# Will this change to a Trainium2 kernel pass its check?

The kernel runs 3 model parts in a row (starcoder3, gmlpb, pe) on the 8 cores of one Trainium2 chip. It is written with Tile and Bass and kept as a source tree under src/, which a build step joins into one file. The check builds it, runs it in the instruction-level simulator with the race detector on, and compares the outputs with a reference. The source before the change passes.

## The change

~~~diff
--- a/src/schedule.py
+++ b/src/schedule.py
@@ -22,7 +22,8 @@
     k.rest = Rest(k, GAPS)
     setup.identity(k)
     layer.first_loads(k)
-    layer.attention(k, layer.queries(k))
+    layer.queries(k)
+    layer.attention(k)
     layer.mlp(k)
     low = gm_layer.run(k)
     pe_layer.run(k, [low])
--- a/src/starcoder3/config.py
+++ b/src/starcoder3/config.py
@@ -9,6 +9,7 @@
 PIECES = KT // PIECE
 COLS = WIDTH // 512
 ROWS = 16 * TILES
+SENDS, HALF = 2, KT // 2
 class Chunk:
     def __init__(self, name, first, n, sends=PIECES):
         self.name, self.first, self.n, self.sends = name, first, n, sends
--- a/src/starcoder3/kv.py
+++ b/src/starcoder3/kv.py
@@ -1,37 +1,33 @@
 from src.common.flip import flip
-from src.starcoder3.config import CHUNKS, KT, P, PIECE, ROWS, TILES
+from src.common.order import section
+from src.starcoder3.config import CHUNKS, HALF, KT, P, PIECE, ROWS, TILES
 PSUM, TURNED = 6, 7
-def products(k, g):
+def run(k):
     m = k.mem
-    psum = k.bank(PSUM)[:, 0 : 4 * ROWS].rearrange("q (w t) -> q w t", w=4)
-    if g == 0:
+    with section(k, "sc_kv"):
+        psum = k.bank(PSUM)[:, 0 : 4 * ROWS].rearrange("q (w t) -> q w t", w=4)
         which = m["ident"][0:4, 0:4].unsqueeze(2).to_broadcast([4, 4, ROWS])
         k.pe.matmul(psum, m["sc_bias_kv"][:], which, start=True, stop=False)
-    for j in range(PIECE):
-        for w in range(4):
-            weights = m[f"sc_w{'kv'[w // 2]}{g}"][:, j, P * (w % 2) : P * (w % 2) + P]
-            for c in CHUNKS:
-                out, own = psum[:, w, 16 * c.first : 16 * c.first + c.rows], m[f"sc_h1{c.name}_own{g}"]
-                last = (PIECE * g + j, w, c) == (KT - 1, 3, CHUNKS[-1])
-                product = k.pe.matmul(out, weights, own[:, j, :], start=False, stop=last)
-    return k.PE.mark(product)
-def values(k, product):
-    m, psum = k.mem, k.bank(PSUM)[:, 0 : 4 * ROWS].rearrange("q (w t) -> q w t", w=4)
-    k.DVE.wait(product)
-    copied = k.DVE.mark(k.dve.tensor_copy(m["sc_v_own"][:], psum[:, 2:4, :]))
-    k.ACT.wait(copied)
-    dup = m["sc_k_dup"][:].rearrange("q (g n) t -> q g n t", g=2)
-    done = k.ACT.mark(k.act.copy(dup, psum[:, 0:2, :].unsqueeze(2).to_broadcast([128, 2, 4, ROWS])))
-    k.over(done, "sc_k_dup", PSUM)
-    return copied
-def turn(k, copied):
-    m = k.mem
-    k.PE.wait(copied)
-    view, turned = flip(k, TURNED, [m["sc_v_own"][:, g, :] for g in range(2)], m["ident"][:], P)
-    k.DVE.wait(turned)
-    dup = m["sc_v_dup"][:].rearrange("r (g n) d -> r g n d", g=2)
-    done = k.DVE.mark(k.dve.tensor_copy(dup, view[0:ROWS].unsqueeze(2).to_broadcast([ROWS, 2, 4, P])))
-    k.over(done, "sc_v_dup", TURNED)
+        for kt in range(KT):
+            for w in range(4):
+                weights = m[f"sc_w{'kv'[w // 2]}{kt // PIECE}"][:, kt % PIECE, P * (w % 2) : P * (w % 2) + P]
+                for c in CHUNKS:
+                    out, own = psum[:, w, 16 * c.first : 16 * c.first + c.rows], m[f"sc_h1{c.name}_own{kt // HALF}"]
+                    last = (kt, w, c) == (KT - 1, 3, CHUNKS[-1])
+                    product = k.pe.matmul(out, weights, own[:, kt % HALF, :], start=False, stop=last)
+        product = k.PE.mark(product)
+        k.DVE.wait(product)
+        copied = k.DVE.mark(k.dve.tensor_copy(m["sc_v_own"][:], psum[:, 2:4, :]))
+        k.PE.wait(copied)
+        view, turned = flip(k, TURNED, [m["sc_v_own"][:, g, :] for g in range(2)], m["ident"][:], P)
+        k.ACT.wait(copied)
+        dup = m["sc_k_dup"][:].rearrange("q (g n) t -> q g n t", g=2)
+        done = k.ACT.mark(k.act.copy(dup, psum[:, 0:2, :].unsqueeze(2).to_broadcast([128, 2, 4, ROWS])))
+        k.over(done, "sc_k_dup", PSUM)
+        k.DVE.wait(turned)
+        dup = m["sc_v_dup"][:].rearrange("r (g n) d -> r g n d", g=2)
+        done = k.DVE.mark(k.dve.tensor_copy(dup, view[0:ROWS].unsqueeze(2).to_broadcast([ROWS, 2, 4, P])))
+        k.over(done, "sc_v_dup", TURNED)
 def send(k, meet):
     m = k.mem
     own = m["sc_v_dup"][:].rearrange("r s d -> r (s d)").rearrange_multi_partition("(t p) f -> t p f", t=TILES)
--- a/src/starcoder3/layer.py
+++ b/src/starcoder3/layer.py
@@ -12,20 +12,19 @@
 from src.gmlpb.config import OWN as GM_OWN
 from src.pe import loads as pe_loads
 from src.starcoder3 import attend, down, kv, ln1, loads, q, residual, up
-from src.starcoder3.config import A, B, C, CHUNKS, COLS, M, PIECES, TILES, UP_BLOCKS
+from src.starcoder3.config import A, B, C, CHUNKS, COLS, M, PIECES, SENDS, TILES, UP_BLOCKS
 def first_loads(k):
     k.stream.send(loads.rows(k))
     k.side_stream.send([loads.affine(k)])
-    k.stream.send([loads.w_q(k, g) for g in range(4)])
-    k.stream.send([load for g in range(4) for load in loads.w_kv(k, g)], max_dma_last_dim=768)
+    k.stream.send([load for g in range(4) for load in loads.w_kv(k, g)], max_dma_last_dim=1536)
+    k.stream.send([loads.w_q(k, g) for g in range(4)], max_dma_last_dim=2304)
 def other_vectors(k):
     name, dmas = k.vec.loads(1, gm_loads.vectors(k) + pe_loads.vectors(k))
     dmas += k.vec.own_loads(1, gm_loads.own_vectors(k), GM_BLOCKS, GM_OWN)
     k.stream.send([(name, dmas)] + gm_loads.biases(k))
 def queries(k):
-    m, made = k.mem, q.Queries(k)
-    woven = attend.Woven(k, made)
-    outs = [m[f"sc_h1{c.name}{g}"][:] for c in CHUNKS for g in range(PIECES)] + [m["sc_k_raw"][:], m["sc_v"][:]]
+    m = k.mem
+    outs = [m[f"sc_h1{c.name}{g}"][:] for c in CHUNKS for g in range(SENDS)] + [m["sc_k_raw"][:], m["sc_v"][:]]
     with meeting(k, outs, phases=1) as meet:
         setup.matrices(k)
         table(k, ACT.Exp)
@@ -34,26 +33,22 @@
         k.side_stream.send([loads.bias_kv(k), loads.vectors(k), loads.rotation(k)])
         ln1.run(k)
         ln1.send(k, meet, A)
-        ln1.send(k, meet, B, range(2))
+        kv.run(k)
+        kv.send(k, meet)
+        ln1.send(k, meet, B)
         ln1.vectors(k)
         ln1.tables(k)
-        with section(k, "sc_qA"):
-            made.first(woven.att)
-        kv.send(k, meet)
-        ln1.send(k, meet, B, range(2, PIECES))
-        later_loads(k)
-        woven.run("sc_att0", 5, lambda: made.second(woven.att), spare=5)
-    return woven
-def later_loads(k):
-    k.stream.hold([f"sc_h1B{PIECES - 2}"])
+    k.stream.hold(["sc_h1B0"])
     k.stream.send([loads.w_o(k, h) for h in range(3)] + loads.residual(k))
     k.stream.send([loads.w_up(k, g) for g in range(2)])
     other_vectors(k)
     k.stream.send([loads.w_up(k, g) for g in range(2, PIECES)], max_dma_last_dim=768)
     setup.wide_matrices(k)
-def attention(k, woven):
-    m = k.mem
+def attention(k):
+    queries = q.Queries(k)
+    m, woven = k.mem, attend.Woven(k, queries)
     outs = [m[f"sc_recv{t}"][:] for t in range(TILES)] + [m[f"sc_h2{c.name}{i}"][:] for c in (A, M) for i in range(c.sends)]
+    woven.run("sc_att0", 5, lambda: queries.run(woven.att), spare=5)
     with meeting(k, outs, phases=3) as meet:
         woven.run("sc_att0b", 3, spare=3)
         attend.send(k, meet, 0)
--- a/src/starcoder3/ln1.py
+++ b/src/starcoder3/ln1.py
@@ -3,7 +3,7 @@
 from src.common.norm_rows import center_scale, row_stats
 from src.common.order import Ring, section
 from src.common.setup import turn_vectors
-from src.starcoder3.config import A, B, P, PIECE, PIECES, SCALE, TILES, TOKENS, block, piece
+from src.starcoder3.config import A, B, P, PIECE, PIECES, SCALE, SENDS, TILES, TOKENS, block, piece
 def run(k):
     m = k.mem
     with section(k, "sc_stats"):
@@ -15,10 +15,10 @@
         for g in range(PIECES):
             if g + 1 < PIECES:
                 turned.append(turn(k, g + 1))
-            k.over(evacuate(k, A, g, *turned[g]), f"sc_h1A_own{g}")
+            k.over(evacuate(k, A, g, *turned[g]), f"sc_h1A_own{g // SENDS}")
         for g in range(PIECES):
             last = evacuate(k, B, g, *turned[g])
-            k.over(last, f"sc_h1B_own{g}")
+            k.over(last, f"sc_h1B_own{g // SENDS}")
         k.over(last, *BANKS["first_norm"])
 def turn(k, g):
     m, n = k.mem, piece(k.mem["sc_n"][:], g)
@@ -29,7 +29,8 @@
     in_ = view.rearrange("q n (p t) -> q n t p", t=TILES)[:, :, chunk.first : chunk.first + chunk.n, :]
     temp = k.mem["sc_temp1"][:, 0 : PIECE * chunk.rows].rearrange("q (n t p) -> q n t p", n=PIECE, p=16)
     k.DVE.wait(turned)
-    out = k.mem[f"sc_h1{chunk.name}_own{g}"][:].rearrange("q n (t p) -> q n t p", p=16)
+    own = k.mem[f"sc_h1{chunk.name}_own{g // SENDS}"][:, PIECE * (g % SENDS) : PIECE * (g % SENDS + 1), :]
+    out = own.rearrange("q n (t p) -> q n t p", p=16)
     return affine(k, out, in_, k.affine("g_a", tiles), k.affine("b_a", tiles), temp)[1]
 def affine_columns(k):
     with section(k, "sc_affine"):
@@ -41,9 +42,9 @@
 def vectors(k):
     with section(k, "sc_vectors"):
         turn_vectors(k, 0, 5, scaled=[("sc_b_q", SCALE)])
-def send(k, meet, chunk, pieces=range(PIECES)):
-    for g in pieces:
-        meet.gather_turned(k.mem[f"sc_h1{chunk.name}{g}"][:], k.mem[f"sc_h1{chunk.name}_own{g}"])
+def send(k, meet, chunk):
+    for i in range(SENDS):
+        meet.gather_turned(k.mem[f"sc_h1{chunk.name}{i}"][:], k.mem[f"sc_h1{chunk.name}_own{i}"])
 def tables(k):
     m = k.mem
     with section(k, "sc_tables"):
--- a/src/starcoder3/plan.py
+++ b/src/starcoder3/plan.py
@@ -1,5 +1,5 @@
 from src.common.kern import BF16, F32
-from src.starcoder3.config import A, AFTER, B, C, COLS, HEADS, KT, M, P, PIECE, PIECES, ROWS, TILES, TOKENS, UP_BLOCKS, WIDE, WIDTH
+from src.starcoder3.config import A, AFTER, B, C, COLS, HALF, HEADS, KT, M, P, PIECE, PIECES, ROWS, SENDS, TILES, TOKENS, UP_BLOCKS, WIDE, WIDTH
 SLOT = 6144
 RA, RB, RC, RD, RE, RF, S = 0, 31232, 61952, 92672, 129536, 147968, 166400
 def place(k, s):
@@ -11,7 +11,7 @@
     at("sc_h2C0", [128, 8, KT, C.rows], BF16, s + 4608, ("sc_upA", "gm_0"))
     at("sc_bias_o", [PIECES, WIDE], BF16, s + 10752, ("start", "sc_upB"))
     s += 12288
-    at("sc_bias_kv", [4, P], BF16, s, ("start", "sc_q"))
+    at("sc_bias_kv", [4, P], BF16, s, ("start", "sc_kv"))
     places = {"bias0": s, "att": s + 4096, "mix": s + 16640, "h2own": s + 20480, "end": s + 24320, "late": s - 7680}
     attention(at, places)
     at("sc_bias_down", [PIECES, WIDE], BF16, places["bias0"] + 2048, ("sc_upB", "end"))
@@ -47,8 +47,8 @@
     return places
 def weights(at):
     for g in range(4):
-        at(f"sc_wk{g}", [128, 6, 256], BF16, RB + SLOT * g, ("start", "sc_q"))
-        at(f"sc_wv{g}", [128, 6, 256], BF16, RB + SLOT * g + 3072, ("start", "sc_q"))
+        at(f"sc_wk{g}", [128, 6, 256], BF16, RB + SLOT * g, ("start", "sc_kv"))
+        at(f"sc_wv{g}", [128, 6, 256], BF16, RB + SLOT * g + 3072, ("start", "sc_kv"))
         at(f"sc_wq{g}", [128, 6, 384], BF16, RE + 4608 * g, ("start", "sc_q"))
         at(f"sc_wup{g}", [128, 6, 768], BF16, RD + 9216 * g, ("start", "gm_0"))
     for h in range(HEADS):
@@ -63,11 +63,11 @@
     at("sc_temp1", [128, PIECE * B.rows], F32, RC + 4 * SLOT + 3072, ("start", "sc_ln1"))
     at("sc_n", [ROWS, WIDTH], BF16, RC + SLOT, ("start", "sc_ln1"))
     own = RC + 2 * SLOT
-    for g in range(PIECES):
-        at(f"sc_h1A_own{g}", [128, PIECE, A.rows], BF16, own + 384 * g, ("start", "sc_kv"))
-        at(f"sc_h1B_own{g}", [128, PIECE, B.rows], BF16, own + 1536 + 576 * g, ("start", "sc_kv"))
-        at(f"sc_h1A{g}", [128, 8, PIECE, A.rows], BF16, RA + 3200 * g, ("start", "sc_q"))
-        at(f"sc_h1B{g}", [128, 8, PIECE, B.rows], BF16, RA + 12800 + 4608 * g, ("start", "sc_att"))
+    for g in range(SENDS):
+        at(f"sc_h1A_own{g}", [128, HALF, A.rows], BF16, own + 768 * g, ("start", "sc_kv"))
+        at(f"sc_h1B_own{g}", [128, HALF, B.rows], BF16, own + 1536 + 1152 * g, ("start", "sc_kv"))
+        at(f"sc_h1A{g}", [128, 8, HALF, A.rows], BF16, RA + 6400 * g, ("start", "sc_q"))
+        at(f"sc_h1B{g}", [128, 8, HALF, B.rows], BF16, RA + 12800 + 9216 * g, ("start", "sc_att"))
     at("sc_v_own", [128, 2, ROWS], BF16, RC + 2 * SLOT + 3840, ("start", "sc_kv"))
     at("sc_k_dup", [128, 8, ROWS], BF16, RC + 2 * SLOT + 4352, ("start", "sc_kv"))
     at("sc_v_dup", [ROWS, 8, 128], BF16, RC + 3 * SLOT, ("start", "sc_kv"))
--- a/src/starcoder3/q.py
+++ b/src/starcoder3/q.py
@@ -2,15 +2,15 @@
 from src.common.order import Ring
 from src.common.rope import Rotation
 from src.common.rows import by_tile, natural
-from src.starcoder3 import kv
-from src.starcoder3.config import A, B, CHUNKS, HEADS, KT, P, PIECE, PIECES, SCALE
+from src.common.setup import idle
+from src.starcoder3.config import A, B, CHUNKS, HALF, HEADS, KT, P, PIECE, PIECES, SCALE
 def bank_of(head, chunk):
     return BANKS["queries"][head + HEADS * CHUNKS.index(chunk)]
 def products(k, head, c, tiles):
     m, out = k.mem, by_tile(k.bank(bank_of(head, c))[:, 0 : c.size])
     for kt in tiles:
         w = m[f"sc_wq{kt // PIECE}"][:, kt % PIECE, P * head : P * head + P]
-        moving = natural(m[f"sc_h1{c.name}{kt // PIECE}"][:, :, kt % PIECE, :], 0, c.n)
+        moving = natural(m[f"sc_h1{c.name}{kt // HALF}"][:, :, kt % HALF, :], 0, c.n)
         product = k.pe.matmul(out, w, moving, start=kt == 0, stop=kt == KT - 1)
     return k.PE.mark(product)
 class Queries:
@@ -32,27 +32,22 @@
         m = self.k.mem
         raw, out, cos, sin = natural(m["sc_k_raw"][:], c.first, c.n), m["sc_kT"], m["sc_cos"], m["sc_sin"]
         self.ready["k", c] = self.rotation.finish(out[:, c.cols], raw, None, cos[:, c.cols], sin[:, c.cols], by_tile)
-    def first(self, att):
+    def run(self, att):
         k = self.k
         self.rotation.banks = att.scores
-        query = lambda head, g: products(k, head, A, range(PIECE * g, PIECE * (g + 1)))
         for g in range(PIECES - 1):
             for head in range(HEADS):
-                query(head, g)
-            kv.products(k, g)
-        copied = kv.values(k, kv.products(k, PIECES - 1))
+                products(k, head, A, range(PIECE * g, PIECE * (g + 1)))
         for head in range(HEADS):
-            self.start(head, A, query(head, PIECES - 1))
-            if head == 0:
-                kv.turn(k, copied)
+            point = self.start(head, A, products(k, head, A, range(PIECE * (PIECES - 1), KT)))
+            if head < 2:
+                att.banks.free(point, at=head)
             else:
+                att.out_credit[BANKS["mixed"]] = point
+            if head:
                 self.finish()
-        self.over()
-    def second(self, att):
-        self.finish()
-        for head in range(HEADS):
-            products(self.k, head, B, range(PIECE))
-        self.keys(A)
+            else:
+                self.keys(A)
         self.rotation.banks = att.banks
     def over(self):
         k = self.k
@@ -68,9 +63,10 @@
             point = products(self.k, head, B, range(PIECE * n, PIECE * (n + 1)))
             if n == 3:
                 banks.free(self.start(head, B, point), at=head)
-        order = [(0, 1), (1, 1), (2, 1)], [(0, 2), (1, 2), (2, 2)], [(0, 3)], [(1, 3)], [(2, 3)]
+        order = [(0, 0), (1, 0), (2, 0)], [(0, 1), (1, 1), (2, 1)], [(0, 2), (0, 3)], [(1, 2), (1, 3)], [(2, 2), (2, 3)]
         jobs = [[lambda mixed, one=one: some(*one) for one in ones] for ones in order] + [[]]
-        for i in (3, 4, 5):
+        jobs[0].insert(0, lambda mixed: idle(self.k, 2, banks))
+        for i in (0, 3, 4, 5):
             jobs[i].insert(0, lambda mixed: self.finish())
         jobs[1].append(lambda mixed: self.keys(B))
         return jobs
~~~

## Review

The diff moves the key and value products into kv.run, reorders the loads of weights, and merges the gathers of h1; plan.py changes with it. Where is each tile of the plan placed, and until which stage does it live?

~~~text
$ cat -n src/starcoder3/plan.py | sed -n '1,80p'
1	from src.common.kern import BF16, F32
2	from src.starcoder3.config import A, AFTER, B, C, COLS, HEADS, KT, M, P, PIECE, PIECES, ROWS, TILES, TOKENS, UP_BLOCKS, WIDE, WIDTH
3	SLOT = 6144
4	RA, RB, RC, RD, RE, RF, S = 0, 31232, 61952, 92672, 129536, 147968, 166400
5	def place(k, s):
6	    at = k.mem.place
7	    weights(at)
8	    first_norm(at)
9	    for i, c in enumerate(AFTER):
10	        at(f"sc_x1{c.name}", [c.wide, WIDE], BF16, s + 1536 * i, ("start", "end"))
11	    at("sc_h2C0", [128, 8, KT, C.rows], BF16, s + 4608, ("sc_upA", "gm_0"))
12	    at("sc_bias_o", [PIECES, WIDE], BF16, s + 10752, ("start", "sc_upB"))
13	    s += 12288
14	    at("sc_bias_kv", [4, P], BF16, s, ("start", "sc_q"))
15	    places = {"bias0": s, "att": s + 4096, "mix": s + 16640, "h2own": s + 20480, "end": s + 24320, "late": s - 7680}
16	    attention(at, places)
17	    at("sc_bias_down", [PIECES, WIDE], BF16, places["bias0"] + 2048, ("sc_upB", "end"))
18	    for i in range(2):
19	        at(f"sc_h2A_own{i}", [128, KT // 2, A.rows], BF16, places["bias0"] + 2048 + 768 * i, ("sc_collectA", "sc_upA"))
20	        at(f"sc_h2M_own{i}", [128, KT // 2, M.rows], BF16, (places["h2own"] + 2560, places["end"] + 3200)[i], ("sc_collectA", "sc_upA"))
21	        at(f"sc_h2A{i}", [128, 8, KT // 2, A.rows], BF16, RA + 6400 * i, ("sc_collectA", "sc_upA"))
22	        at(f"sc_h2M{i}", [128, 8, KT // 2, M.rows], BF16, RA + 12800 + 9216 * i, ("sc_collectA", "sc_upB"))
23	    at("sc_h2C_own0", [128, KT, C.rows], BF16, places["h2own"], ("sc_upA", "sc_upB"))
24	    for i, c in enumerate(AFTER):
25	        at(f"sc_n2{c.name}", [c.wide, WIDE], BF16, RB + (0, SLOT, SLOT + 1536)[i], ("sc_collectA", ("sc_collectA", "sc_upA", "sc_upB")[i]))
26	    at("sc_temp2", [128, PIECE * M.rows], F32, places["att"] + 11392, ("sc_collectA", "sc_upB"))
27	    hid = places["att"]
28	    for c in AFTER:
29	        for b in range(UP_BLOCKS):
30	            at(f"sc_hid{c.name}{b}", [128, c.size], BF16, hid, ("sc_upA", {"A": "gm_1", "M": "pe_in", "C": "pe_att"}[c.name]))
31	            hid += 2 * c.size
32	    for t in range(TILES):
33	        part = ("sc_collectA" if t == 4 else "sc_att", "sc_att" if t < 2 else "sc_collectA")
34	        at(f"sc_part{t}", [128, WIDTH], BF16, RB + SLOT * t, part)
35	        at(f"sc_recv{t}", [128, WIDTH], BF16, RC + SLOT * t, ("sc_att", "sc_collectA"))
36	        if t < 4:
37	            low = RB + SLOT * t if t < 3 else RB + SLOT * 2 + 5120
38	            at(f"sc_low_part{t}", [128, 512], BF16, low, ("sc_upB", "gm_0"))
39	            at(f"sc_low_recv{t}", [128, 512], BF16, RC + SLOT * t, ("sc_upA", "gm_0"))
40	        size, life = (WIDTH - 512, ("gm_0", "gm_1") if t < 2 else ("gm_1", "pe_att")) if t < 4 else (WIDTH, ("gm_1", "pe_mid"))
41	        at(f"sc_high_part{t}", [128, size], BF16, RB + SLOT * (t + 1) - 2 * size, life)
42	        at(f"sc_high_recv{t}", [128, size], BF16, RD + 5120 * t, ("gm_1", "pe_in") if t < 2 else ("pe_in", "end"))
43	    at("sc_affine", [128, 4, KT], F32, places["end"] + 2560, ("start", "sc_upA"))
44	    at("vec_rows1", [128, 128], BF16, places["end"] + 2944, ("start", "sc_upA"))
45	    at("sc_affine_raw", [4 * PIECES, P * PIECE], BF16, RC + 4 * SLOT + 1280, ("start", "sc_ln1"))
46	    at("sc_y0", [16 * (TILES - 1), 512], BF16, places["end"], ("gm_0", "end"))
47	    return places
48	def weights(at):
49	    for g in range(4):
50	        at(f"sc_wk{g}", [128, 6, 256], BF16, RB + SLOT * g, ("start", "sc_q"))
51	        at(f"sc_wv{g}", [128, 6, 256], BF16, RB + SLOT * g + 3072, ("start", "sc_q"))
52	        at(f"sc_wq{g}", [128, 6, 384], BF16, RE + 4608 * g, ("start", "sc_q"))
53	        at(f"sc_wup{g}", [128, 6, 768], BF16, RD + 9216 * g, ("start", "gm_0"))
54	    for h in range(HEADS):
55	        at(f"sc_wo{h}", [128, WIDTH], BF16, RF + SLOT * h, ("start", "sc_collectA"))
56	    for b in range(UP_BLOCKS):
57	        base, first = (RE, "sc_att") if b < 3 else (RF, "sc_upA")
58	        at(f"sc_wdlow{b}", [128, 512], BF16, base + SLOT * (b % 3), (first, "pe_att"))
59	        at(f"sc_wdhigh{b}", [128, WIDTH - 512], BF16, base + SLOT * (b % 3) + 1024, (first, "pe_att"))
60	def first_norm(at):
61	    at("sc_x_0", [ROWS, WIDTH // 2], BF16, RC, ("start", "sc_ln1"))
62	    at("sc_x_1", [ROWS, WIDTH // 2], BF16, RB + 4 * SLOT, ("start", "sc_ln1"))
63	    at("sc_temp1", [128, PIECE * B.rows], F32, RC + 4 * SLOT + 3072, ("start", "sc_ln1"))
64	    at("sc_n", [ROWS, WIDTH], BF16, RC + SLOT, ("start", "sc_ln1"))
65	    own = RC + 2 * SLOT
66	    for g in range(PIECES):
67	        at(f"sc_h1A_own{g}", [128, PIECE, A.rows], BF16, own + 384 * g, ("start", "sc_kv"))
68	        at(f"sc_h1B_own{g}", [128, PIECE, B.rows], BF16, own + 1536 + 576 * g, ("start", "sc_kv"))
69	        at(f"sc_h1A{g}", [128, 8, PIECE, A.rows], BF16, RA + 3200 * g, ("start", "sc_q"))
70	        at(f"sc_h1B{g}", [128, 8, PIECE, B.rows], BF16, RA + 12800 + 4608 * g, ("start", "sc_att"))
71	    at("sc_v_own", [128, 2, ROWS], BF16, RC + 2 * SLOT + 3840, ("start", "sc_kv"))
72	    at("sc_k_dup", [128, 8, ROWS], BF16, RC + 2 * SLOT + 4352, ("start", "sc_kv"))
73	    at("sc_v_dup", [ROWS, 8, 128], BF16, RC + 3 * SLOT, ("start", "sc_kv"))
74	    at("sc_rot_raw", [128, 2, TILES, 64], BF16, RC + 3 * SLOT + 2048, ("start", "sc_ln1"))
75	    at("vec_rows0", [128, 128], BF16, RC + 3 * SLOT + 4608, ("start", "sc_q"))
76	def attention(at, places):
77	    s = places["att"]
78	    at("sc_q", [128, HEADS, TOKENS], BF16, s, ("sc_q", "sc_att"))
79	    at("sc_kT", [128, TOKENS], BF16, s + 3840, ("sc_q", "sc_att"))
80	    at("sc_v", [128, TILES, 128], BF16, s + 5120, ("sc_kv", "sc_att"))
~~~

The diff rewrites q.py, where the queries start and finish. What does the whole class Queries do with banks and ready points?

~~~text
$ cat -n src/starcoder3/q.py | sed -n '1,80p'
1	from src.common.arena import BANKS
2	from src.common.order import Ring
3	from src.common.rope import Rotation
4	from src.common.rows import by_tile, natural
5	from src.starcoder3 import kv
6	from src.starcoder3.config import A, B, CHUNKS, HEADS, KT, P, PIECE, PIECES, SCALE
7	def bank_of(head, chunk):
8	    return BANKS["queries"][head + HEADS * CHUNKS.index(chunk)]
9	def products(k, head, c, tiles):
10	    m, out = k.mem, by_tile(k.bank(bank_of(head, c))[:, 0 : c.size])
11	    for kt in tiles:
12	        w = m[f"sc_wq{kt // PIECE}"][:, kt % PIECE, P * head : P * head + P]
13	        moving = natural(m[f"sc_h1{c.name}{kt // PIECE}"][:, :, kt % PIECE, :], 0, c.n)
14	        product = k.pe.matmul(out, w, moving, start=kt == 0, stop=kt == KT - 1)
15	    return k.PE.mark(product)
16	class Queries:
17	    def __init__(self, k):
18	        self.k, self.raws, self.begun = k, Ring([f"sc_raw{i}" for i in range(3)]), []
19	        self.rotation = Rotation(k, "half_turn", self.raws, [f"sc_turn{i}" for i in range(4)], None)
20	        self.ready = {}
21	    def start(self, head, c, product):
22	        k, psum = self.k, self.k.bank(bank_of(head, c))[:, 0 : c.size]
23	        _, point = self.rotation.start(psum, product, k.vec("sc_b_q", head), SCALE)
24	        self.begun.append((head, c, self.raws.at, point))
25	        return point
26	    def finish(self):
27	        m, (head, c, at, point) = self.k.mem, self.begun.pop(0)
28	        out, cos, sin = m["sc_q"][:, head, c.cols], m["sc_cos"][:, c.cols], m["sc_sin"][:, c.cols]
29	        raw = m[self.raws.buffers[at]][:, 0 : c.size]
30	        self.ready[head, c] = self.rotation.finish(out, raw, point, cos, sin, at=at)
31	    def keys(self, c):
32	        m = self.k.mem
33	        raw, out, cos, sin = natural(m["sc_k_raw"][:], c.first, c.n), m["sc_kT"], m["sc_cos"], m["sc_sin"]
34	        self.ready["k", c] = self.rotation.finish(out[:, c.cols], raw, None, cos[:, c.cols], sin[:, c.cols], by_tile)
35	    def first(self, att):
36	        k = self.k
37	        self.rotation.banks = att.scores
38	        query = lambda head, g: products(k, head, A, range(PIECE * g, PIECE * (g + 1)))
39	        for g in range(PIECES - 1):
40	            for head in range(HEADS):
41	                query(head, g)
42	            kv.products(k, g)
43	        copied = kv.values(k, kv.products(k, PIECES - 1))
44	        for head in range(HEADS):
45	            self.start(head, A, query(head, PIECES - 1))
46	            if head == 0:
47	                kv.turn(k, copied)
48	            else:
49	                self.finish()
50	        self.over()
51	    def second(self, att):
52	        self.finish()
53	        for head in range(HEADS):
54	            products(self.k, head, B, range(PIECE))
55	        self.keys(A)
56	        self.rotation.banks = att.banks
57	    def over(self):
58	        k = self.k
59	        end = (k.PE, k.PE.count, k.section_id)
60	        for name, keys in (("sc_q", False), ("sc_kT", True)):
61	            here = [point for (what, _), point in self.ready.items() if (what == "k") == keys and point[2] == k.section_id]
62	            k.over([end] + here[-1:], name)
63	        self.raws.over(k)
64	        for _, _, at, point in self.begun:
65	            k.over(point, self.raws.buffers[at])
66	    def jobs(self, banks):
67	        def some(head, n):
68	            point = products(self.k, head, B, range(PIECE * n, PIECE * (n + 1)))
69	            if n == 3:
70	                banks.free(self.start(head, B, point), at=head)
71	        order = [(0, 1), (1, 1), (2, 1)], [(0, 2), (1, 2), (2, 2)], [(0, 3)], [(1, 3)], [(2, 3)]
72	        jobs = [[lambda mixed, one=one: some(*one) for one in ones] for ones in order] + [[]]
73	        for i in (3, 4, 5):
74	            jobs[i].insert(0, lambda mixed: self.finish())
75	        jobs[1].append(lambda mixed: self.keys(B))
76	        return jobs
~~~

q.py takes BANKS from arena.py, and its line 50 shows that the old first() ended with self.over(), which the new run() omits. Which banks does each name hold, and how does the arena place tiles by their stages?

~~~text
$ cat -n src/common/arena.py | sed -n '1,60p'
1	import math
2	from concourse import mybir
3	from src.stages import WHEN
4	SLAB = 207 * 1024
5	BANKS = {
6	    "scores": (0, 1),
7	    "turned": (2, 3),
8	    "mixed": 4,
9	    "beside": (5, 6, 7),
10	    "first_norm": (0, 1, 2, 3),
11	    "queries": (2, 3, 4, 5, 6, 7),
12	    "hidden": (0, 1, 2, 3, 4, 5),
13	    "sums_m": (6, 7),
14	    "low": (4, 5, 6),
15	    "rest": (6, 7),
16	    "rest_sums": (4, 5),
17	}
18	class Placed:
19	    def __init__(self, name, handle, touch):
20	        self.name, self.handle, self.touch, self.shape = name, handle, touch, handle.shape
21	    def __getitem__(self, key):
22	        self.touch(self.name, self.handle)
23	        return self.handle[key]
24	class Arena:
25	    def __init__(self, nc, touch):
26	        self.nc, self.touch = nc, touch
27	        self.base = -(-nc.sbuf_base // 32) * 32
28	        nc.alloc_sbuf_tensor("arena", [128, SLAB], mybir.dt.uint8)
29	        self.placed, self.tensors = [], {}
30	    def place(self, name, shape, dtype, offset, life):
31	        size, life = math.prod(shape[1:]) * mybir.dt.size(dtype), (WHEN[life[0]], WHEN[life[1]])
32	        assert offset % 32 == 0 and offset + size <= SLAB, (name, offset, size)
33	        for other, at, length, lives in self.placed:
34	            apart = at + length <= offset or offset + size <= at or lives[1] < life[0] or life[1] < lives[0]
35	            assert apart, f"{name} {offset, size, life} meets {other} {at, length, lives}"
36	        self.placed.append((name, offset, size, life))
37	        handle = self.nc.alloc_sbuf_tensor_at(name, list(shape), dtype, offset=self.base + offset)
38	        self.tensors[name] = Placed(name, handle, self.touch)
39	    def __getitem__(self, name):
40	        return self.tensors[name]
~~~

q.py imports Ring from order.py, where section is also defined. What semaphores, waits and ring positions do they issue, and what does closing a section do?

~~~text
$ cat -n src/common/order.py | sed -n '1,60p'
1	from contextlib import contextmanager
2	class Line:
3	    def __init__(self, k, engine, name):
4	        self.k, self.engine, self.count = k, engine, 0
5	        self.sem = k.tc.alloc_semaphore(name)
6	    def mark(self, instruction):
7	        instruction.then_inc(self.sem, 1)
8	        self.count += 1
9	        return self, self.count, self.k.section_id
10	    def wait(self, *points):
11	        for point in points:
12	            if isinstance(point, list):
13	                self.wait(*point)
14	            elif point and point[2] == self.k.section_id:
15	                self.engine.wait_ge(point[0].sem, point[1])
16	    def wait_own(self):
17	        self.engine.wait_ge(self.sem, self.count)
18	class Ring:
19	    def __init__(self, buffers):
20	        self.buffers, self.credit, self.turn, self.at = list(buffers), [None] * len(buffers), 0, 0
21	    def take(self, writer):
22	        self.at = self.turn % len(self.buffers)
23	        self.turn += 1
24	        writer.wait(self.credit[self.at])
25	        return self.buffers[self.at]
26	    def free(self, points, at=None):
27	        self.credit[self.at if at is None else at] = points
28	    def over(self, k):
29	        for name, points in zip(self.buffers, self.credit):
30	            if points:
31	                k.over(points, name)
32	@contextmanager
33	def section(k, name):
34	    k.section_id += 1
35	    for line in k.lines:
36	        line.count = 0
37	    k.touched, k.listed, k.users, done = {}, {}, {}, {}
38	    with k.tc.tile_critical(name=name, done=done):
39	        yield
40	        unnamed = set(k.users) - {tensor[:].tensor.name for tensor in k.touched.values()}
41	        assert not unnamed, f"{unnamed} not named in the section: Tile would wait for everything"
42	        for name, tensor in k.touched.items():
43	            points = k.listed.get(name) or k.ends(tensor)
44	            for point in points:
45	                done.setdefault((point[0].sem, point[1]), []).append(tensor[:])
46	        for line in k.lines:
47	            if line.count:
48	                done.setdefault((line.sem, line.count), [])
49	    k.touched = k.listed = None
~~~

order.py shows counts that restart in each section and that Ring.free stores only one credit. The diff builds attend.Woven on the queries. What does Woven schedule and which banks does it hold?

~~~text
$ cat -n src/starcoder3/attend.py | sed -n '1,80p'
1	from src.common.arena import BANKS
2	from src.common.attention import Attention, Tile
3	from src.common.order import Ring
4	from src.common.parts import Parts
5	from src.common.weave import run as run_woven
6	from src.common.weave import weave
7	from src.starcoder3.config import A, B, COLS, HEADS, P, TILES, WINDOW_TILES
8	OUT = BANKS["mixed"]
9	SUMS = 15
10	def query_tile(k, t, head, ready):
11	    m, first, chunk = k.mem, max(0, t - WINDOW_TILES + 1), A if t < B.first else B
12	    n, bank = t - first + 1, OUT
13	    return Tile(
14	        query=lambda: m["sc_q"][:, head, P * t : P * t + P],
15	        keys=lambda: m["sc_kT"][:, P * first : P * t + P],
16	        masks=[(n - 1, "causal")] + ([(0, "window")] if n == WINDOW_TILES else []),
17	        value=lambda j: m["sc_v"][:, first + j, :],
18	        n=n,
19	        out=lambda: k.bank(bank)[:, P * head : P * head + P],
20	        bank=bank,
21	        last=head == HEADS - 1,
22	        written=lambda: [ready[head, chunk], ready["k", chunk]],
23	    )
24	def project(k, parts, t, j, ready=None):
25	    m, cols = k.mem, slice(512 * j, 512 * j + 512)
26	    pairs = [(m["sc_mix"][:, h, P * t : P * t + P], m[f"sc_wo{h}"][:, cols]) for h in range(HEADS)]
27	    parts.group(f"sc_part{t}", m[f"sc_part{t}"][:, cols], pairs, ready)
28	class Woven:
29	    def __init__(self, k, queries):
30	        self.k, self.extra = k, []
31	        weights, turned = Ring([f"sc_p{i}" for i in range(3)]), Ring([f"sc_pT{i}" for i in range(3)])
32	        self.att, self.over = Attention(k, Ring(BANKS["scores"]), weights, turned, Ring(BANKS["turned"])), queries.over
33	        self.banks = Ring(BANKS["beside"])
34	        self.parts = Parts(k, self.banks)
35	        self.queries = queries.jobs(self.banks)
36	        steps = [query_tile(k, t, head, queries.ready) for t in range(TILES) for head in range(HEADS)]
37	        self.it = weave(k, self.att, steps, HEADS, self.mixed_out, self.pieces, lambda i: i % 3 == 2 or i >= SUMS)
38	    def pieces(self, i):
39	        late = i - HEADS - 2
40	        queries = self.queries.pop(0) if self.queries else []
41	        if late < 0:
42	            return queries
43	        t, first = late // HEADS, 2 * (late % HEADS)
44	        which = range(first, first + 2)
45	        if t == 1:
46	            which = (range(3), range(3, 6), ())[late % HEADS]
47	        if t == 3:
48	            which = (range(6), (), ())[late % HEADS]
49	        work = [lambda mixed, j=j: project(self.k, self.parts, t, j, mixed[t]) for j in which]
50	        if late % HEADS == 0:
51	            work = [lambda mixed: None] * len(work) + work
52	        if i < SUMS:
53	            return queries + work
54	        return [self.extra.pop(0) for _ in range(len(self.extra))]
55	    def mixed_out(self, t):
56	        psum = self.k.bank(OUT)[:, 0 : P * HEADS].rearrange("q (h t) -> q h t", h=HEADS)
57	        return self.k.mem["sc_mix"][:, :, P * t : P * t + P], psum
58	    def run(self, name, iterations, before=None, spare=0):
59	        run_woven(self.k, name, self.att, self.banks, iterations, self.it, "sc_mix", before, self.over, spare)
60	def send(k, meet, t, pieces=range(COLS)):
61	    cols = slice(512 * pieces.start, 512 * pieces.stop)
62	    meet.scatter_rows((k.mem[f"sc_recv{t}"][:, cols], k.mem[f"sc_part{t}"][:, cols]))
63	assert COLS == 6
~~~

attend.py imports weave and its run from weave.py. Which order do the jobs, the spare turns and the attention steps take there?

~~~text
$ cat -n src/common/weave.py | sed -n '1,60p'
1	from src.common.order import section
2	from src.common.setup import idle
3	def weave(k, att, steps, heads, mixed_out, pieces, act_turns=lambda i: i % 3 == 2):
4	    mixed, n = {}, len(steps)
5	    for i in range(n + 2):
6	        work = list(pieces(i))
7	        for following in ([steps[0]] if i == 0 else []) + steps[i + 1 : i + 2]:
8	            att.begin(following)
9	        if i < n:
10	            att.middle(steps[i])
11	        for piece in work[: len(work) // 2]:
12	            piece(mixed)
13	        if 0 < i <= n:
14	            att.turn(steps[i - 1], act_turns(i))
15	        for piece in work[len(work) // 2 :]:
16	            piece(mixed)
17	        if i > 1:
18	            before = steps[i - 2]
19	            done = att.product(before)
20	            if before.last:
21	                u = (i - 2) // heads
22	                out, psum = mixed_out(u)
23	                k.ACT.wait(done)
24	                mixed[u] = att.out_credit[before.bank] = k.ACT.mark(k.act.copy(out, psum))
25	        yield i
26	    return mixed
27	def run(k, name, att, banks, iterations, it, mix, before=None, after=None, spare=0):
28	    with section(k, name):
29	        if before:
30	            before()
31	        for _ in range(iterations):
32	            next(it)
33	        if spare:
34	            idle(k, spare, banks)
35	        att.over(mix)
36	        banks.over(k)
37	        if after:
38	            after()
~~~

attend.py gives the rings of scores and turned banks to Attention, and weave.py line 24 sets out_credit. Which credits do the score, turn and mix steps wait for before writing a bank?

~~~text
$ cat -n src/common/attention.py | sed -n '1,80p'
1	from src.common.flip import flip
2	from src.common.softmax import exponent, scale_rows
3	SLOTS = 6
4	class Tile:
5	    def __init__(self, query, keys, masks, value, n, out, bank, last, written=lambda: None):
6	        self.query, self.keys, self.masks, self.value, self.n = query, keys, masks, value, n
7	        self.out, self.bank, self.last, self.written = out, bank, last, written
8	class Attention:
9	    def __init__(self, k, scores, weights, turned, banks):
10	        self.k, self.scores, self.weights, self.turned, self.banks = k, scores, weights, turned, banks
11	        self.count, self.out_credit, self.last = 0, {}, {}
12	        self.outs = set()
13	    def begin(self, tile):
14	        k, width, keys = self.k, 128 * tile.n, tile.keys()
15	        scores = k.bank(self.scores.take(k.PE))[:, 0:width]
16	        view = scores if len(keys.shape) == 2 else scores.rearrange("q (t c p) -> q t c p", c=8, p=16)
17	        k.PE.wait(tile.written())
18	        last = k.pe.matmul(view, tile.query(), keys, start=True, stop=not tile.masks)
19	        for i, (at, mask) in enumerate(tile.masks):
20	            cols = scores[:, 128 * at : 128 * at + 128]
21	            last = k.pe.matmul(cols, k.mem["ident"][:], k.mem[mask][:], start=False, stop=i == len(tile.masks) - 1)
22	        tile.slot, tile.small = self.count % len(self.weights.buffers), f"att_small{self.count % SLOTS}"
23	        self.count += 1
24	        top, tile.total = k.mem[tile.small][:, 0:1], lambda: k.mem[tile.small][:, 1:2]
25	        free = self.weights.credit[tile.slot]
26	        tile.exp = exponent(k, self.p(tile), scores, top, tile.total(), k.PE.mark(last), free)
27	        self.scores.free(tile.exp)
28	        self.last[self.weights.buffers[tile.slot]] = self.last[tile.small] = tile.exp
29	    def p(self, tile):
30	        return self.k.mem[self.weights.buffers[tile.slot]][:, 0 : 128 * tile.n]
31	    def middle(self, tile):
32	        tile.scaled = scale_rows(self.k, self.p(tile), tile.total(), tile.exp)
33	        self.last[self.weights.buffers[tile.slot]] = self.last[tile.small] = tile.scaled
34	    def turn(self, tile, on_act):
35	        k, p = self.k, self.p(tile)
36	        bank = self.banks.take(k.PE)
37	        k.PE.wait(tile.scaled)
38	        blocks = [p[:, 128 * j : 128 * j + 128] for j in range(tile.n)]
39	        view, turned = flip(k, bank, blocks, k.mem["ident"][:], 128)
40	        self.weights.credit[tile.slot] = self.last[self.weights.buffers[tile.slot]] = turned
41	        line, copy = (k.ACT, k.act.copy) if on_act else (k.DVE, k.dve.tensor_copy)
42	        tile.turned = self.turned.take(line)
43	        tile.turned_at = self.turned.at
44	        line.wait(turned)
45	        tile.ready = line.mark(copy(self.pT(tile), view))
46	        self.banks.free(tile.ready)
47	        self.last[tile.turned] = tile.ready
48	    def pT(self, tile):
49	        return self.k.mem[tile.turned][:, 0 : 128 * tile.n].rearrange("p (n w) -> p n w", w=128)
50	    def product(self, tile):
51	        k, pT = self.k, self.pT(tile)
52	        k.PE.wait(tile.ready, self.out_credit.get(tile.bank))
53	        self.outs.add(tile.bank)
54	        for j in range(tile.n):
55	            last = k.pe.matmul(tile.out(), tile.value(j), pT[:, j, :], start=j == 0, stop=j == tile.n - 1)
56	        tile.done = k.PE.mark(last)
57	        self.turned.credit[tile.turned_at] = self.last[tile.turned] = tile.done
58	        return tile.done
59	    def over(self, mix):
60	        k = self.k
61	        self.scores.over(k)
62	        self.banks.over(k)
63	        for name, point in self.last.items():
64	            k.over(point, name)
65	        for bank in self.outs:
66	            copied = self.out_credit.get(bank)
67	            points = [(k.PE, k.PE.count, k.section_id)] + ([copied] if copied and copied[2] == k.section_id else [])
68	            k.over(points, mix, bank)
~~~

q.py imports the class Rotation from rope.py. Which buffers and banks do start and finish use, and which waits guard the reuse of sc_raw and sc_turn?

~~~text
$ cat -n src/common/rope.py | sed -n '1,50p'
1	from src.common.kern import ACT, OP
2	class Rotation:
3	    def __init__(self, k, turn, raws, temps, banks):
4	        self.k, self.turn, self.raws, self.temps, self.banks = k, turn, raws, temps, banks
5	    def start(self, psum, ready, bias, scale):
6	        k = self.k
7	        raw = k.mem[self.raws.take(k.ACT)][:, 0 : psum.shape[-1]]
8	        k.ACT.wait(ready)
9	        return raw, k.ACT.mark(k.act.activation(raw, psum, ACT.Identity, bias=bias, scale=scale))
10	    def finish(self, out, raw, ready, cos, sin, view=lambda ap: ap, at=None):
11	        k, n = self.k, cos.shape[-1]
12	        bank = k.bank(self.banks.take(k.PE))[:, 0:n]
13	        k.PE.wait(ready)
14	        turned = k.PE.mark(k.pe.matmul(view(bank), k.mem[self.turn][:], raw, start=True, stop=True))
15	        self.temps = self.temps[2:] + self.temps[:2]
16	        t1, t2 = (k.mem[self.temps[i]][:, 0:n] for i in range(2))
17	        k.DVE.wait(ready)
18	        k.DVE.mark(k.dve.tensor_tensor(view(t1), raw, view(cos), OP.mult))
19	        k.DVE.wait(turned)
20	        free = k.DVE.mark(k.dve.tensor_tensor(t2, bank, sin, OP.mult))
21	        k.DVE.wait_own()
22	        self.banks.free(free)
23	        done = k.DVE.mark(k.dve.tensor_tensor(out, t1, t2, OP.add))
24	        if at is not None:
25	            self.raws.free([turned, free], at)
26	        return done
~~~

The changed jobs call idle from setup.py with the banks that Woven passes. What does idle write and read?

~~~text
$ cat -n src/common/setup.py | sed -n '1,80p'
1	from src.common import consts
2	from src.common.attention import SLOTS
3	from src.common.flip import flip
4	from src.common.kern import BF16, F32
5	from src.common.order import Ring, section
6	NAMES = (("ident", 128), ("ones", 128), ("causal", 128), ("window", 128), ("half_turn", 128), ("pair_turn", 128), ("firsts", 96), ("pick", 240))
7	NAMES += (("mean", 128),)
8	def place(k, offset):
9	    at = k.mem.place
10	    for name, width in NAMES:
11	        at(name, [128, width], BF16, offset, ("start", "end"))
12	        offset += 2 * width
13	    at("spread", [4, 128], BF16, offset, ("start", "end"))
14	    at("moments", [128, 4], BF16, offset + 256, ("start", "end"))
15	    offset += 288
16	    for page in range(2):
17	        at(f"vec{page}", [128, 128], F32, offset + 512 * page, ("start", "end"))
18	    at("small", [128, 64], F32, offset + 1024, ("start", "end"))
19	    at("minus_half", [128, 8], F32, offset + 1280, ("start", "end"))
20	    at("scratch", [128, 8], F32, offset + 1312, ("start", "end"))
21	    for i in range(SLOTS):
22	        at(f"att_small{i}", [128, 2], F32, offset + 1344 + 32 * i, ("start", "end"))
23	    return offset + 1344 + 32 * SLOTS
24	def identity(k):
25	    with section(k, "identity"):
26	        consts.identity(k, k.mem["ident"][:])
27	        k.POOL.mark(k.pool.memset(k.mem["minus_half"][:], -0.5))
28	def matrices(k):
29	    m = k.mem
30	    with section(k, "matrices"):
31	        k.pool.memset(m["ones"][:], 1.0)
32	        k.pool.memset(m["vec_rows1"][:], 0.0)
33	        consts.half_turn(k, m["half_turn"][:])
34	        consts.causal_mask(k, m["causal"][:])
35	        consts.window_mask(k, m["window"][:])
36	        consts.row_picker(k, m["pick"][:])
37	        consts.pair_turn(k, m["pair_turn"][:])
38	def wide_matrices(k):
39	    m = k.mem
40	    with section(k, "wide_matrices"):
41	        consts.first_pieces(k, m["firsts"][:])
42	        consts.mean_of_four(k, m["mean"][:])
43	        consts.spread(k, m["spread"][:])
44	def turn_vectors(k, page, bank, scaled=()):
45	    m, n = k.mem, k.vec.used[page]
46	    view, turned = flip(k, bank, [m[f"vec_rows{page}"][0:n, :]], m["ident"][:], n)
47	    k.ACT.wait(turned)
48	    point = k.ACT.mark(k.act.copy(m[f"vec{page}"][:, 0:n], view[:, 0, :]))
49	    for name, factor in scaled:
50	        k.ACT.wait_own()
51	        cols = k.vec.columns(name)
52	        point = k.ACT.mark(k.act.mul(cols, cols, factor))
53	    k.over(point, bank, f"vec{page}")
54	def table(k, function):
55	    with section(k, f"table_{function}"):
56	        k.ACT.mark(k.act.activation(k.mem["scratch"][:, 0:1], k.mem["minus_half"][:, 0:1], function))
57	def idle(k, n, banks):
58	    bank = banks.take(k.PE)
59	    for i in range(n):
60	        moving = k.mem["ident"][:, 0:1].to_broadcast([128, 512])
61	        last = k.pe.matmul(k.bank(bank), k.mem["ident"][:], moving, start=True, stop=True)
62	    banks.free(k.PE.mark(last))
63	def warm(k, n, name, bank=7):
64	    with section(k, f"warm_{name}"):
65	        banks = Ring([bank])
66	        idle(k, n, banks)
67	        banks.over(k)
~~~

The diff writes two pieces into each sc_h1 own tile in ln1.py. Which engine writes the slices, and which section ends cover them?

~~~text
$ cat -n src/starcoder3/ln1.py | sed -n '1,70p'
1	from src.common.arena import BANKS
2	from src.common.flip import affine, flip
3	from src.common.norm_rows import center_scale, row_stats
4	from src.common.order import Ring, section
5	from src.common.setup import turn_vectors
6	from src.starcoder3.config import A, B, P, PIECE, PIECES, SCALE, TILES, TOKENS, block, piece
7	def run(k):
8	    m = k.mem
9	    with section(k, "sc_stats"):
10	        small = m["small"]
11	        stats, mv = small[:, 0:36].rearrange("p (n s) -> p n s", s=6), small[:, 48:50]
12	        row_stats(k, [lambda i=i: m[f"sc_x_{i // 3}"][:, 512 * (i % 3) : 512 * (i % 3) + 512] for i in range(6)], stats, mv)
13	    with section(k, "sc_ln1"):
14	        turned = [turn(k, 0)]
15	        for g in range(PIECES):
16	            if g + 1 < PIECES:
17	                turned.append(turn(k, g + 1))
18	            k.over(evacuate(k, A, g, *turned[g]), f"sc_h1A_own{g}")
19	        for g in range(PIECES):
20	            last = evacuate(k, B, g, *turned[g])
21	            k.over(last, f"sc_h1B_own{g}")
22	        k.over(last, *BANKS["first_norm"])
23	def turn(k, g):
24	    m, n = k.mem, piece(k.mem["sc_n"][:], g)
25	    k.PE.wait(center_scale(k, n, piece(m[f"sc_x_{g // 2}"][:], g % 2), m["small"][:, 48:50]))
26	    return flip(k, BANKS["first_norm"][g], [block(n, j) for j in range(PIECE)], m["ident"][:], 16 * TILES)
27	def evacuate(k, chunk, g, view, turned):
28	    tiles = range(PIECE * g, PIECE * (g + 1))
29	    in_ = view.rearrange("q n (p t) -> q n t p", t=TILES)[:, :, chunk.first : chunk.first + chunk.n, :]
30	    temp = k.mem["sc_temp1"][:, 0 : PIECE * chunk.rows].rearrange("q (n t p) -> q n t p", n=PIECE, p=16)
31	    k.DVE.wait(turned)
32	    out = k.mem[f"sc_h1{chunk.name}_own{g}"][:].rearrange("q n (t p) -> q n t p", p=16)
33	    return affine(k, out, in_, k.affine("g_a", tiles), k.affine("b_a", tiles), temp)[1]
34	def affine_columns(k):
35	    with section(k, "sc_affine"):
36	        raw = k.mem["sc_affine_raw"][:].rearrange("r (p j) -> r j p", j=PIECE)
37	        view, turned = flip(k, 5, [raw[:, j, :] for j in range(PIECE)], k.mem["ident"][:], 4 * PIECES)
38	        out = k.mem["sc_affine"][:].rearrange("p i (g j) -> p i g j", j=PIECE)
39	        k.ACT.wait(turned)
40	        k.ACT.mark(k.act.copy(out, view.rearrange("p j (i g) -> p i g j", g=PIECES)))
41	def vectors(k):
42	    with section(k, "sc_vectors"):
43	        turn_vectors(k, 0, 5, scaled=[("sc_b_q", SCALE)])
44	def send(k, meet, chunk, pieces=range(PIECES)):
45	    for g in pieces:
46	        meet.gather_turned(k.mem[f"sc_h1{chunk.name}{g}"][:], k.mem[f"sc_h1{chunk.name}_own{g}"])
47	def tables(k):
48	    m = k.mem
49	    with section(k, "sc_tables"):
50	        for i, name in enumerate(("sc_cos", "sc_sin")):
51	            view = k.bank16(i)[:, 0:TOKENS].rearrange("d (j p) -> d j p", p=P)
52	            for half in range(2):
53	                for j in range(TILES):
54	                    block = m["sc_rot_raw"][:, i, j, :]
55	                    turned = k.pe.transpose(view[64 * half : 64 * half + 64, j, :], block, m["ident"][:])
56	            line, copy = ((k.ACT, k.act.copy), (k.DVE, k.dve.tensor_copy))[i]
57	            line.wait(k.PE.mark(turned))
58	            out = m[name][:].rearrange("d (p j) -> d j p", p=P)
59	            k.over(line.mark(copy(out, view)), name, i)
~~~

The lines showed that idle in job 0 advances the beside ring by one, and that all query banks 2 to 7 get credits. attend.py builds Parts on that ring. Does Parts.group wait for the credit of the bank it takes, and does its choice of engine depend on the ring turn that idle shifts?

~~~text
$ cat -n src/common/parts.py | sed -n '1,30p'
1	class Parts:
2	    def __init__(self, k, banks, engines=("act", "dve")):
3	        self.k, self.banks, self.turn, self.last = k, banks, 0, {}
4	        self.evacuate_by(engines)
5	    def evacuate_by(self, engines):
6	        k = self.k
7	        lines = {"act": (k.ACT, k.act.copy), "dve": (k.DVE, k.dve.tensor_copy)}
8	        self.engines = [lines[name] for name in engines]
9	    def group(self, name, out, pairs, ready=None):
10	        k = self.k
11	        bank = self.banks.take(k.PE)
12	        each = ready if isinstance(ready, list) else [ready] + [None] * len(pairs)
13	        psum = k.bank(bank)[0 : out.shape[0], :]
14	        for i, (w, m) in enumerate(pairs):
15	            k.PE.wait(each[i])
16	            product = k.pe.matmul(psum, w, m, start=i == 0, stop=i == len(pairs) - 1)
17	        product = k.PE.mark(product)
18	        line, copy = self.engines[self.turn % len(self.engines)]
19	        self.turn += 1
20	        line.wait(product)
21	        done = line.mark(copy(out, psum))
22	        self.banks.free(done)
23	        self.last.setdefault(name, {})[line] = done
24	        k.over([point for point in self.last[name].values() if point[2] == k.section_id], name)
25	        return done
~~~

The changed code takes HALF, SENDS and B from config.py, and the diff prints only part of that file. What are KT, the rows of A and B and their first tiles, on which the sizes and slices above depend?

~~~text
$ cat -n src/starcoder3/config.py | sed -n '1,50p'
1	P = 128
2	TOKENS, WIDTH, HIDDEN, CORES = 640, 3072, 6144, 8
3	HEADS, DIM = 3, 128
4	SCALE = 0.088388348
5	KT = WIDTH // P
6	TILES, WINDOW_TILES = 5, 4
7	UP_BLOCKS = HIDDEN // CORES // P
8	PIECE = 6
9	PIECES = KT // PIECE
10	COLS = WIDTH // 512
11	ROWS = 16 * TILES
12	class Chunk:
13	    def __init__(self, name, first, n, sends=PIECES):
14	        self.name, self.first, self.n, self.sends = name, first, n, sends
15	        self.size, self.rows, self.wide = P * n, 16 * n, 64 * n
16	        self.tiles = range(first, first + n)
17	        self.cols = slice(P * first, P * first + self.size)
18	        self.at = slice(first, first + n)
19	A, B = Chunk("A", 0, 2, 2), Chunk("B", 2, 3)
20	CHUNKS = (A, B)
21	M, C = Chunk("M", 2, 2, 2), Chunk("C", 4, 1, 1)
22	AFTER = (A, M, C)
23	def second_norm(k, chunk, g, own=""):
24	    n = PIECES // chunk.sends
25	    tensor, tiles = k.mem[f"sc_h2{chunk.name}{own}{g // n}"][:], slice(PIECE * (g % n), PIECE * (g % n + 1))
26	    return tensor[:, tiles, :] if own else tensor[:, :, tiles, :]
27	def chunk_of(t):
28	    return AFTER[min(t // 2, 2)]
29	WIDE = PIECE * P
30	PARTS = ((0, 512), (512, WIDE - 512))
31	def piece(rows, g):
32	    return rows[:, P * PIECE * g : P * PIECE * (g + 1)]
33	def block(rows, j):
34	    return rows.rearrange("r (p j) -> r j p", j=PIECE)[:, j, :]
~~~

config.py gives KT 24, A with 32 rows and B with 48, so the slices fit. The DMA size limit was not read and stays open. Does the check on the changed kernel agree?

## Verdict

1. The change merges eight h1 gathers into four, gives the key and value products their own section, and runs the A queries in sc_att0.
2. Bytes: h1A holds 8*12*32*2 = 6144 in a step of 6400; h1B holds 8*12*48*2 = 9216, so B1 ends at 12800+18432 = 31232 = RB. The own tiles end at 1536+2*1152 = 3840, where sc_v_own begins (plan.py 71). No overlap.
3. Slices: ln1 writes piece g to tile g//2 at 6*(g%2); readers use kt//12 and kt%12, the same columns. DVE writes both halves in order, so the later over() covers them.
4. Banks 2 and 3 get the ACT read of heads 0 and 1 as ring credit, bank 4 as out_credit; turn, rotation and product wait for these.
5. Job 0 is finish, idle, then products: idle writes bank 5 before the start=True product. The ring shifts by one, but parts.py 11 takes banks with their credits.
6. Order: heads 0 and 1 finish in run(), head 2 at i=0, before step 2 begins at i=1; B head 0 finishes at i=3, before step 6 begins at i=5.
7. The DMA sizes (max_dma_last_dim 1536, 2304) are open but weigh little. The weightiest risk, bank reuse in sc_att0, is closed by step 4.

Forecast: passes.

## The check

~~~text
tile_stack_starcoder3_gmlpb_pe.py: 50 modules, 2142 lines
Relative error of output 0 in the simulator: 4.863e-03
Relative error of output 1 in the simulator: 7.335e-03
Relative error of output 2 in the simulator: 7.850e-03
1 passed
~~~

## What the pass rests on

The check passed, as the verdict said, but step 4 of the verdict overrated the bank credits: finish() in q.py makes PE wait for each ACT read (rope.py line 13) before the turn banks and bank 4 are reused. More weight lies on the end point of the merged sc_h1A_own tiles. Does the gather really depend on the later of the two points?

Each merged tile sc_h1A_own is written by DVE in two pieces in sc_ln1, and k.over lists the point of the second piece because the later call replaces the first. The gather of ln1.send reads the whole tile and waits for the listed point. With the over call kept for even g, the listed point is that of the first piece, so the broadcast that Pool starts can read the half that DVE has not yet written. Nothing else that was read orders it. The kernel should fail with a data race on sc_h1A_own.

~~~diff
--- a/src/starcoder3/ln1.py
+++ b/src/starcoder3/ln1.py
@@ -15,7 +15,9 @@
         for g in range(PIECES):
             if g + 1 < PIECES:
                 turned.append(turn(k, g + 1))
-            k.over(evacuate(k, A, g, *turned[g]), f"sc_h1A_own{g // SENDS}")
+            point = evacuate(k, A, g, *turned[g])
+            if g % SENDS == 0:
+                k.over(point, f"sc_h1A_own{g // SENDS}")
         for g in range(PIECES):
             last = evacuate(k, B, g, *turned[g])
             k.over(last, f"sc_h1B_own{g // SENDS}")
~~~

A data race in the run is likely: the race detector should name RaceCondition between the DVE write of the second piece of sc_h1A_own0 or sc_h1A_own1 and the gather's read of that tile.

~~~text
tile_stack_starcoder3_gmlpb_pe.py: 50 modules, 2144 lines
E   concourse.bass_interp.WorkerRaceCondition: Worker process crashed during simulation: 2 (exit code 1)
E   Worker 2 raised bass_rust.RaceCondition: Single-core race (core 1)
E   READ(timed_kernel/sc_h1A_own0_153) without proper synchronization with prior op WRITE(timed_kernel/sc_h1A_own0_153) which is DVE instruction #15, but this READ is only synchronized with DVE instructions through #12.
E   Prior Instruction I-579 : DVE TensorTensor wait:S[dve_line]>=9 out=[dt.bfloat16@timed_kernel/sc_h1A_own0_153_set+192:[[384, 128], [1, 192]]] in=[dt.float32@timed_kernel/sc_temp1_151_set:[[288, 128], [1, 192]], dt.float32@timed_kernel/sc_affine_252_set+30:[[96, 128], [1, 6], [0, 2], [0, 16]]] op=AluOpType.add  update:S[dve_line]++1 layer=timed_kernel
E   Current Instruction I-623 :  PL RemoteDMABroadcastHostgenTriggerAnt wait:S[monotonic_255]>=R[Pool_monotonic_255_cnt] out=[dt.bfloat16@timed_kernel/sc_h1A0_155_set:[[3072, 128], [1, 3072]]] in=[dt.bfloat16@timed_kernel/sc_h1A_own0_153_set:[[384, 128], [1, 384]]] contiguous_bytes=768 remote_sem=119 remote_sem_name=collective_0_88 local_sem_update=SyncUpdate(sync_type='semaphore', id=125, ant_name='collective_6_88', update_mode='sem-add-imm', update_value=16, update_reg=None) src_stride_d=0 src_stride_i=262144 src_stride_j=0 dst_stride_s=768 dst_stride_i=262144 dst_stride_j=0 dim_i=128 dim_j=1 dst_shared=False cce=0 cce_dtype=0 replica_group_size=8 port_peer_only=False  layer=timed_kernel
E   Prior WRITE AP: PhysicalAccessPattern(ap=[[384, 128], [1, 192]], offset=192, dtype=dt.bfloat16, dynamic_ap_info=None, memref='timed_kernel/sc_h1A_own0_153', memsetref='timed_kernel/sc_h1A_own0_153_set', shape_register=None, bass_ap=None)
E   Current READ AP: PhysicalAccessPattern(ap=[[384, 128], [1, 384]], offset=0, dtype=dt.bfloat16, dynamic_ap_info=None, memref='timed_kernel/sc_h1A_own0_153', memsetref='timed_kernel/sc_h1A_own0_153_set', shape_register=None, bass_ap=None)
E   Shadow view of prior WRITE:123
E   Shadow view of current READ:373
E   Prior Instruction Traceback:
E     File "test_sim_stack_starcoder3_gmlpb_pe.py", line 1161, in test_tile_stack_starcoder3_gmlpb_pe
E       _rtest()
E     File "test_sim_stack_starcoder3_gmlpb_pe.py", line 867, in test_tile_stack_starcoder3_gmlpb_pe
E       _ret = tile_stack_starcoder3_gmlpb_pe_kernel(tc, ins, outs)
E     File "src/main.py:7, in tile_stack_starcoder3_gmlpb_pe_kernel
E       schedule__run(common_kern__Kern(tc, ins, outs))
E     File "src/schedule.py:18, in schedule__run
E       schedule__program(k)
E     File "src/schedule.py:25, in schedule__program
E       starcoder3_layer__queries(k)
E     File "src/starcoder3/layer.py:34, in starcoder3_layer__queries
E       starcoder3_ln1__run(k)
E     File "src/starcoder3/ln1.py:18, in starcoder3_ln1__run
E       point = starcoder3_ln1__evacuate(k, starcoder3_config__A, g, *turned[g])
E     File "src/starcoder3/ln1.py:36, in starcoder3_ln1__evacuate
E       return common_flip__affine(k, out, in_, k.affine("g_a", tiles), k.affine("b_a", tiles), temp)[1]
E     File "src/common/flip.py:20, in common_flip__affine
E       return read, k.DVE.mark(k.dve.tensor_tensor(out, temp, spread(bias), common_kern__OP.add))
E     File "src/common/kern.py:18, in call
E       return method(*args, **kwargs)
E   Current Instruction Traceback:
E     File "test_sim_stack_starcoder3_gmlpb_pe.py", line 1161, in test_tile_stack_starcoder3_gmlpb_pe
E       _rtest()
E     File "test_sim_stack_starcoder3_gmlpb_pe.py", line 867, in test_tile_stack_starcoder3_gmlpb_pe
E       _ret = tile_stack_starcoder3_gmlpb_pe_kernel(tc, ins, outs)
E     File "src/main.py:7, in tile_stack_starcoder3_gmlpb_pe_kernel
E       schedule__run(common_kern__Kern(tc, ins, outs))
E     File "src/schedule.py:18, in schedule__run
E       schedule__program(k)
E     File "src/schedule.py:25, in schedule__program
...
E       trigger = self.tc.nc.gpsimd.remote_dma_broadcast_einops(
E     File "concourse/bass.py", line 830, in remote_dma_broadcast_einops
E   caused by RuntimeError: in instruction I-623: OpDebugInfo(OpDebugInfoData { op_name: None, tensorizer_id: None, filename: Some("tile_stack_starcoder3_gmlpb_pe.py"), lineno: Some(707), bass_funcname: Some("common_exchange__Meeting.exchanges"), kernel_name: Some("test_tile_stack_starcoder3_gmlpb_pe:timed_kernel"), 
1 failed
~~~

## Why

In src/starcoder3/ln1.py, section sc_ln1, DVE now writes each sc_h1A_own tile in two pieces, and the changed kernel calls k.over after each of them. It passed. With the call kept for even g alone, the race detector raised RaceCondition on core 1: the gather's read of the whole of sc_h1A_own0 was synchronized only with DVE instructions through #12, while the write of its second half was #15. So the pass needs the gather to wait for the point of the second piece. The runs do not isolate the changes of banks, streams, jobs or the kv section.

In these runs the gather of sc_h1A_own0 held where the point listed for the tile was that of its last DVE write, and raced where it was that of an earlier one.

Read before the verdict: src/starcoder3/plan.py:1-80, src/starcoder3/q.py:1-80, src/common/arena.py:1-60, src/common/order.py:1-60, src/starcoder3/attend.py:1-80, src/common/weave.py:1-60, src/common/attention.py:1-80, src/common/rope.py:1-50, src/common/setup.py:1-80, src/starcoder3/ln1.py:1-70, src/common/parts.py:1-30, src/starcoder3/config.py:1-50.
